# Will this change to a Trainium2 kernel pass its check?

The kernel runs 3 model parts in a row (persimmon, moonl, qwen317) on the 8 cores of one Trainium2 chip. It is written with Tile and Bass and kept as a source tree under src/, which a build step joins into one file. The check builds it, runs it in the instruction-level simulator with the race detector on, and compares the outputs with a reference. The source before the change passes.

## The change

~~~diff
--- a/src/common/consts.py
+++ b/src/common/consts.py
@@ -33,10 +33,12 @@
         for eps, tile in self.eps.items():
             nc.vector.memset(tile[:], eps)
         nc.vector.memset(self.ones[:], 1.0)
-    def rest(self, ctx):
+    def causal(self, ctx):
         g = ctx.nc.gpsimd
         g.memset(self.mask[:], 0.0)
         g.affine_select(self.mask[:], self.mask[:], pattern=[[-1, P]], compare_op=ALU.is_ge, fill=MASKED, base=0, channel_multiplier=1)
+    def picks(self, ctx):
+        g = ctx.nc.gpsimd
         g.memset(self.pick[:], 0.0)
         for r in range(CORES):
             g.affine_select(self.pick[:], self.pick[:], pattern=[[-1, OWN]], compare_op=ALU.not_equal, fill=1.0,
--- a/src/persimmon/attention.py
+++ b/src/persimmon/attention.py
@@ -48,7 +48,6 @@
         if n == 3:
             project.keep_v()
     with ctx.tc.manual_schedule(engines=ENGINES | {mybir.EngineType.Pool}):
-        ctx.const.rest(ctx)
         turned, normed = start.run(ctx, plan)
         loads.own_rows(ctx, plan)
         ctx.const.load_later(ctx)
@@ -56,6 +55,8 @@
     with ctx.tc.manual_schedule(engines={mybir.EngineType.PE}):
         for i in range(c.TILES):
             project = qkv.Project(ctx, plan, i + AHEAD, ps_qk, ps_v) if i + AHEAD < c.TILES else None
+            if i == c.TILES - AHEAD:
+                ctx.const.picks(ctx)
             for h in range(c.MY_HEADS):
                 n, ahead = 128 * (i + 1), i + AHEAD + 1
                 s = scores(ctx, plan, i, h, one_bank if n <= 512 else two_banks)
@@ -74,7 +75,7 @@
                 if h < 2 and ahead < c.TILES:
                     ln1.transpose(ctx, plan, ahead, normed[ahead], h, ps_ln, "act")
                 if h == 2 and ahead + 1 < c.TILES:
-                    normed[ahead + 1] = ln1.rows(ctx, plan, ahead + 1, ln1.moments(ctx, plan, ahead + 1), "gpsimd")
+                    normed[ahead + 1] = ln1.rows(ctx, plan, ahead + 1, ln1.moments(ctx, plan, ahead + 1), "act")
                 if project and len(turned_p) > 1:
                     mix_next()
                 if i >= c.TILES - 2:
--- a/src/persimmon/heads.py
+++ b/src/persimmon/heads.py
@@ -20,8 +20,8 @@
         nc.tensor.transpose(turned[:, k, :], by_column[:, k, :], ctx.const.ident[:count, :count])
     return turned
 def take_vectors(ctx, turned, first, at):
-    ctx.nc.vector.tensor_copy(ctx.const.cols(ROWS[first][0], 32).rearrange("p (n k) -> p n k", k=16),
-                              turned[:, :, at : at + 2].rearrange("p k n -> p n k"))
+    ctx.nc.scalar.copy(ctx.const.cols(ROWS[first][0], 32).rearrange("p (n k) -> p n k", k=16),
+                       turned[:, :, at : at + 2].rearrange("p k n -> p n k"))
 def spread_gains(ctx, plan, bank):
     nc, wide = ctx.nc, ctx.mem.bank("gains", [P, 2, c.HEAD], F32, bank)
     nc.tensor.matmul(wide[:], ctx.const.ones[0:1, :], plan.gain_row[:], start=True, stop=True)
--- a/src/persimmon/loads.py
+++ b/src/persimmon/loads.py
@@ -21,12 +21,14 @@
     plan.w_in = []
     for names, count in (("qk", 4), ("v", 2)):
         pieces, step = [], c.KT // count
+        plan.w_in.append(pieces)
         for n in range(count):
             w = ctx.tile(f"w_{names}_in", [P, len(names), step, c.MY_COLS], BF)
             ctx.stream.load(w, *((w[:, a], ctx.ins[f"persimmon_w_{name}"].rearrange("(p k) c -> p k c", p=P)[:, step * n : step * n + step, :])
                                  for a, name in enumerate(names)))
             pieces.append(w)
-        plan.w_in.append(pieces)
+            if names == "qk" and n == 0:
+                x(ctx, plan, (1,))
 def biases(ctx, plan):
     plan.b_qkv = ctx.tile("b_qkv", [1, 3, c.MY_COLS], BF)
     for n, name in enumerate("qkv"):
--- a/src/persimmon/start.py
+++ b/src/persimmon/start.py
@@ -16,11 +16,10 @@
     warm.pe(ctx, 6, plan.xs[0][0][:, :512], 3)
     moments = ln1.moments(ctx, plan, 0)
     heads.take_vectors(ctx, vectors, 0, 0)
-    nc.vector.tensor_copy(plan.b_col[:, :, 0:1], vectors[:, :, 1:2])
+    nc.scalar.copy(plan.b_col[:, :, 0:1], vectors[:, :, 1:2])
     normed[0] = ln1.rows(ctx, plan, 0, moments)
-    scale(QK, 0, 3, "act")
+    scale(QK, 0, 4, "act")
     ln1.transpose(ctx, plan, 0, normed[0], 0, ring, "act")
-    scale(QK, 3, 4, "act")
     moments = ln1.moments(ctx, plan, 1)
     ln1.transpose(ctx, plan, 0, normed[0], 1, ring, "dve")
     normed[1] = ln1.rows(ctx, plan, 1, moments)
@@ -30,17 +29,18 @@
     bias.blocks(range(4))
     first.blocks(QK, range(4))
     rows = heads.turn_rows(ctx, plan.raw_rows[:], 7)
+    heads.spread_gains(ctx, plan, 3)
     for half, on in enumerate(("act", "dve")):
         ln1.transpose(ctx, plan, 1, normed[1], half, ring, on)
+    heads.take_angles(ctx, plan, rows)
+    heads.tables(ctx, plan)
+    ctx.const.causal(ctx)
     for lo in (4, 8):
         bias.blocks(range(lo, lo + 4))
         first.blocks(QK, range(lo, lo + 4))
     scale(QK, 12, 16, "dve")
     heads.take_vectors(ctx, rows, 2, heads.SIDE)
-    heads.take_angles(ctx, plan, rows)
-    heads.spread_gains(ctx, plan, 3)
-    heads.tables(ctx, plan)
-    scale(V, 0, 6, "act")
+    scale(V, 0, 8, "dve")
     bias.blocks(range(12, 16))
     bias.finish("act")
     first.blocks(QK, range(12, 16))
@@ -50,18 +50,18 @@
     moments = ln1.moments(ctx, plan, 2)
     turned[0] = heads.norm_and_turn(ctx, plan, 0, first.qk)
     normed[2] = ln1.rows(ctx, plan, 2, moments, "act")
+    scale(V, 8, 16, "dve")
     second.blocks(QK, range(4, 16))
     second.bias(QK)
-    scale(V, 6, 16, "act")
     bias = qkv.Bias(ctx, plan, V, 6)
     bias.blocks(range(16))
     bias.finish("dve")
     turned[1] = heads.norm_and_turn(ctx, plan, 1, second.qk)
-    for half, on in enumerate(("act", "dve")):
-        ln1.transpose(ctx, plan, 2, normed[2], half, ring, on)
     first.blocks(V, range(16))
     first.bias(V)
     first.keep_v()
+    for half, on in enumerate(("act", "dve")):
+        ln1.transpose(ctx, plan, 2, normed[2], half, ring, on)
     qkv.transpose(ctx, plan, 0, turned[0], Banks(ctx, "turn", [7]))
     moments = ln1.moments(ctx, plan, 3)
     second.blocks(V, range(16))
--- a/src/schedule.py
+++ b/src/schedule.py
@@ -21,7 +21,6 @@
 def persimmon(ctx, plan, after):
     loads.x(ctx, plan, (0,), 2)
     loads.vectors(ctx, plan)
-    loads.x(ctx, plan, (1,))
     loads.qkv(ctx, plan)
     loads.x(ctx, plan, (2, 3, 4, 5))
     heads.load_rows(ctx, plan)
~~~

## Review

The diff splits the constant setup into causal and picks, moves a load and changes engines in the opening phase. Nothing has been read so far. Question: what does src/persimmon/start.py order before the change, and which tiles, banks and engines do its steps use?

~~~text
$ cat -n src/persimmon/start.py | sed -n '1,80p'
1	from src.common import warm
2	from src.common.arena import Banks
3	from src.common.types import BF, F32, P
4	from src.persimmon import config as c
5	from src.persimmon import heads, ln1, qkv
6	QK, V = 0, 1
7	def run(ctx, plan):
8	    nc, ring = ctx.nc, Banks(ctx, "ln1", [4, 5])
9	    ps_qk, ps_v = Banks(ctx, "qk", [0, 2]), Banks(ctx, "v", [1, 3])
10	    plan.w_qkv, plan.bias = ctx.tile("w_qkv", [P, 3, c.KT, c.MY_COLS], BF), ctx.tile("bias", [P, 3, c.MY_COLS], BF)
11	    plan.b_col = ctx.tile("b_col", [P, c.KT, 32], BF)
12	    nc.vector.memset(plan.b_col[:], 0.0)
13	    scale = lambda part, lo, hi, on: qkv.scale(ctx, plan, part, range(lo, hi), on)
14	    normed, turned = {}, {}
15	    vectors = heads.turn_rows(ctx, plan.rows[0:2, :], 7)
16	    warm.pe(ctx, 6, plan.xs[0][0][:, :512], 3)
17	    moments = ln1.moments(ctx, plan, 0)
18	    heads.take_vectors(ctx, vectors, 0, 0)
19	    nc.vector.tensor_copy(plan.b_col[:, :, 0:1], vectors[:, :, 1:2])
20	    normed[0] = ln1.rows(ctx, plan, 0, moments)
21	    scale(QK, 0, 3, "act")
22	    ln1.transpose(ctx, plan, 0, normed[0], 0, ring, "act")
23	    scale(QK, 3, 4, "act")
24	    moments = ln1.moments(ctx, plan, 1)
25	    ln1.transpose(ctx, plan, 0, normed[0], 1, ring, "dve")
26	    normed[1] = ln1.rows(ctx, plan, 1, moments)
27	    scale(QK, 4, 8, "act")
28	    scale(QK, 8, 12, "dve")
29	    first, bias = qkv.Project(ctx, plan, 0, ps_qk, ps_v), qkv.Bias(ctx, plan, QK, 6)
30	    bias.blocks(range(4))
31	    first.blocks(QK, range(4))
32	    rows = heads.turn_rows(ctx, plan.raw_rows[:], 7)
33	    for half, on in enumerate(("act", "dve")):
34	        ln1.transpose(ctx, plan, 1, normed[1], half, ring, on)
35	    for lo in (4, 8):
36	        bias.blocks(range(lo, lo + 4))
37	        first.blocks(QK, range(lo, lo + 4))
38	    scale(QK, 12, 16, "dve")
39	    heads.take_vectors(ctx, rows, 2, heads.SIDE)
40	    heads.take_angles(ctx, plan, rows)
41	    heads.spread_gains(ctx, plan, 3)
42	    heads.tables(ctx, plan)
43	    scale(V, 0, 6, "act")
44	    bias.blocks(range(12, 16))
45	    bias.finish("act")
46	    first.blocks(QK, range(12, 16))
47	    second = qkv.Project(ctx, plan, 1, ps_qk, ps_v)
48	    second.blocks(QK, range(4))
49	    first.bias(QK)
50	    moments = ln1.moments(ctx, plan, 2)
51	    turned[0] = heads.norm_and_turn(ctx, plan, 0, first.qk)
52	    normed[2] = ln1.rows(ctx, plan, 2, moments, "act")
53	    second.blocks(QK, range(4, 16))
54	    second.bias(QK)
55	    scale(V, 6, 16, "act")
56	    bias = qkv.Bias(ctx, plan, V, 6)
57	    bias.blocks(range(16))
58	    bias.finish("dve")
59	    turned[1] = heads.norm_and_turn(ctx, plan, 1, second.qk)
60	    for half, on in enumerate(("act", "dve")):
61	        ln1.transpose(ctx, plan, 2, normed[2], half, ring, on)
62	    first.blocks(V, range(16))
63	    first.bias(V)
64	    first.keep_v()
65	    qkv.transpose(ctx, plan, 0, turned[0], Banks(ctx, "turn", [7]))
66	    moments = ln1.moments(ctx, plan, 3)
67	    second.blocks(V, range(16))
68	    second.bias(V)
69	    second.keep_v()
70	    normed[3] = ln1.rows(ctx, plan, 3, moments, "act")
71	    return turned, normed
~~~

The diff also edits the attention driver in src/persimmon/attention.py, which has not been read so far. Question: where do the manual schedule blocks begin and end, and at which step of the loop would the picks constants now be written?

~~~text
$ cat -n src/persimmon/attention.py | sed -n '1,80p'
1	from concourse import mybir
2	from src.common import evac, softmax, turn, warm
3	from src.common.arena import Banks
4	from src.common.types import BF, CORES, ENGINES, F32, P
5	from src.persimmon import config as c
6	from src.persimmon import heads, ln1, loads, qkv, start
7	BEHIND, AHEAD = 2, 2
8	def scores(ctx, plan, i, h, ring):
9	    nc, n = ctx.nc, 128 * (i + 1)
10	    s = ring.next([P, max(n, 512)], F32)
11	    for a in range(0, n, 512):
12	        b = min(a + 512, n)
13	        nc.tensor.matmul(s[:, a:b], plan.qT[:, h, 128 * i : 128 * i + 128], plan.kT[:, h // 2, a:b], start=True, stop=b < n)
14	    nc.tensor.matmul(s[:, n - 128 : n], ctx.const.ident[:], ctx.const.mask[:], start=False, stop=True)
15	    return s
16	def turn_p(ctx, i, p, ps_t, on="act"):
17	    ps, pT = ps_t.next([P, c.TILES, P], BF), ctx.tile("pT", [P, c.TILES, P], BF)
18	    turn.blocks(ctx, ps, p, 0, i + 1)
19	    evac.copy(ctx, pT[:, : i + 1, :], ps[:, : i + 1, :], on=on)
20	    return pT
21	def mix(ctx, plan, i, heads, out):
22	    for k in range(i + 1):
23	        for h, pT in heads:
24	            lo = 64 * (h % 2)
25	            ctx.nc.tensor.matmul(out[lo : lo + 64, :], plan.v[:, k, 64 * h : 64 * h + 64], pT[:, k, :], start=k == 0, stop=k == i)
26	def run(ctx, plan, begin_next):
27	    nc = ctx.nc
28	    plan.qT, plan.kT = ctx.tile("qT", [P, c.MY_HEADS, c.TOKENS], BF), ctx.tile("kT", [P, c.PAIRS, c.TOKENS], BF)
29	    nc.vector.memset(plan.qT[:], 0.0)
30	    plan.v = ctx.tile("v", [P, c.TILES, c.MY_COLS], BF)
31	    plan.send = ctx.tile("mix_out", [P, CORES, c.PAIRS, c.TILES, 16], BF)
32	    plan.h = ctx.tile("h", [P, c.KT, c.TOKENS], BF)
33	    ps_qk, ps_v, ps_t, ps_m = (Banks(ctx, name, [bank]) for name, bank in (("qk", 0), ("v", 1), ("turn", 6), ("mix", 7)))
34	    ps_t2 = Banks(ctx, "turn", [0, 6])
35	    one_bank, two_banks, ps_ln = Banks(ctx, "s", [2, 3, 4]), Banks(ctx, "s2", [2, 4]), Banks(ctx, "ln1", [5])
36	    waiting, turned_p = [], []
37	    def turn_next(ring, on="act"):
38	        i, h, p = waiting.pop(0)
39	        turned_p.append((i, h, turn_p(ctx, i, p, ring, on)))
40	    def mix_next():
41	        (i, h, first), (_, _, second) = turned_p.pop(0), turned_p.pop(0)
42	        out = ps_m.next([P, P], F32)
43	        mix(ctx, plan, i, ((h, first), (h + 1, second)), out)
44	        evac.copy(ctx, plan.send[:, :, h // 2, i, :], out[:].rearrange("p (s j) -> p s j", j=16), on="dve")
45	    def after_quarter(project, n):
46	        if n == 1:
47	            turned[project.i] = heads.norm_and_turn(ctx, plan, project.i, project.qk)
48	        if n == 3:
49	            project.keep_v()
50	    with ctx.tc.manual_schedule(engines=ENGINES | {mybir.EngineType.Pool}):
51	        ctx.const.rest(ctx)
52	        turned, normed = start.run(ctx, plan)
53	        loads.own_rows(ctx, plan)
54	        ctx.const.load_later(ctx)
55	    ctx.stage()
56	    with ctx.tc.manual_schedule(engines={mybir.EngineType.PE}):
57	        for i in range(c.TILES):
58	            project = qkv.Project(ctx, plan, i + AHEAD, ps_qk, ps_v) if i + AHEAD < c.TILES else None
59	            for h in range(c.MY_HEADS):
60	                n, ahead = 128 * (i + 1), i + AHEAD + 1
61	                s = scores(ctx, plan, i, h, one_bank if n <= 512 else two_banks)
62	                p, one = ctx.tile("p", [P, c.TOKENS], BF), ctx.tile("one", [P, 4], F32)
63	                softmax.rows(ctx, p[:, :n], s[:, :n], one, nc.vector)
64	                waiting.append((i, h, p))
65	                if not project and len(turned_p) > 1:
66	                    mix_next()
67	                if len(waiting) > BEHIND:
68	                    turn_next(ps_t if project else ps_t2)
69	                if h == (2 if project else 1) and i + 1 < c.TILES:
70	                    qkv.transpose(ctx, plan, i + 1, turned[i + 1], ps_m)
71	                if project:
72	                    project.quarter(h)
73	                    after_quarter(project, h)
74	                if h < 2 and ahead < c.TILES:
75	                    ln1.transpose(ctx, plan, ahead, normed[ahead], h, ps_ln, "act")
76	                if h == 2 and ahead + 1 < c.TILES:
77	                    normed[ahead + 1] = ln1.rows(ctx, plan, ahead + 1, ln1.moments(ctx, plan, ahead + 1), "gpsimd")
78	                if project and len(turned_p) > 1:
79	                    mix_next()
80	                if i >= c.TILES - 2:
~~~

The constants file src/common/consts.py is where the diff splits the method rest, and it has not been read so far. Question: how are mask and pick allocated, and which other constants are loaded or written in this file?

~~~text
$ cat -n src/common/consts.py | sed -n '1,75p'
1	from src.common.stream import small
2	from src.common.types import ALU, BF, CORES, F32, MASKED, OWN, P
3	ROWS = [("persimmon_g_a", 16), ("persimmon_b_a", 16), ("persimmon_g_m", 16), ("persimmon_b_m", 16)]
4	LATER = [("moonl_g_a", 12), ("moonl_g_m", 12)]
5	BLOCKS = [("persimmon_b_up", 8), ("moonl_g_c", 3), ("qwen317_g_a", 16)]
6	COLS = sum(n for _, n in ROWS + LATER + BLOCKS)
7	class Consts:
8	    def __init__(self, ctx):
9	        self.ident = ctx.tile("ident", [P, P], BF)
10	        self.mask = ctx.tile("mask", [P, P], BF)
11	        self.ones = ctx.tile("ones", [P, P], BF)
12	        self.pick = ctx.tile("pick", [P, OWN], BF)
13	        self.pick_i = ctx.tile("pick_i", [P, 6, 6 * OWN], BF)
14	        self.vec, self.at, n = ctx.tile("vec", [P, COLS], F32), {}, 0
15	        for name, count in ROWS + LATER + BLOCKS:
16	            self.at[name] = n
17	            n += count
18	        self.raw = ctx.tile("vec_raw", [P, COLS], BF)
19	        self.eps = {eps: ctx.tile("eps", [P, 1], F32) for eps in (1e-5, 1e-6)}
20	    def _load(self, ctx, vectors, queue):
21	        first, count = self.at[vectors[0][0]], sum(n for _, n in vectors)
22	        for name, n in vectors:
23	            small(ctx, self.raw[:, self.at[name] : self.at[name] + n], ctx.ins[name].rearrange("(p k) -> p k", p=P), queue)
24	        return lambda: ctx.nc.vector.tensor_copy(self.vec[:, first : first + count], self.raw[:, first : first + count])
25	    def log_and_exp(self, ctx):
26	        ctx.nc.scalar.preload_act_table_set("natural_log_exp_and_others")
27	    def first(self, ctx):
28	        nc = ctx.nc
29	        self.log_and_exp(ctx)
30	        nc.gpsimd.memset(self.ident[:], 1.0)
31	        nc.gpsimd.affine_select(self.ident[:], self.ident[:], pattern=[[-1, P]], compare_op=ALU.is_equal,
32	                                fill=0.0, base=0, channel_multiplier=1)
33	        for eps, tile in self.eps.items():
34	            nc.vector.memset(tile[:], eps)
35	        nc.vector.memset(self.ones[:], 1.0)
36	    def rest(self, ctx):
37	        g = ctx.nc.gpsimd
38	        g.memset(self.mask[:], 0.0)
39	        g.affine_select(self.mask[:], self.mask[:], pattern=[[-1, P]], compare_op=ALU.is_ge, fill=MASKED, base=0, channel_multiplier=1)
40	        g.memset(self.pick[:], 0.0)
41	        for r in range(CORES):
42	            g.affine_select(self.pick[:], self.pick[:], pattern=[[-1, OWN]], compare_op=ALU.not_equal, fill=1.0,
43	                            base=-OWN * r, channel_multiplier=1)
44	        g.memset(self.pick_i[:], 0.0)
45	        for i in range(6):
46	            g.tensor_copy(self.pick_i[:, i, OWN * i : OWN * i + OWN], self.pick[:])
47	    def load_later(self, ctx):
48	        self.widen_later = self._load(ctx, LATER, "gpsimd")
49	        self.rows, n = ctx.tile("vec_rows", [sum(n for _, n in BLOCKS), P], BF), 0
50	        for name, blocks in BLOCKS:
51	            small(ctx, self.rows[n : n + blocks, :], ctx.ins[name].rearrange("(k p) -> k p", p=P), "gpsimd")
52	            n += blocks
53	    def later(self, ctx):
54	        nc, count = ctx.nc, sum(n for _, n in BLOCKS)
55	        self.widen_later()
56	        turned = ctx.mem.bank("vecT", [P, count], BF, 7)
57	        nc.tensor.transpose(turned[:], self.rows[:], self.ident[:count, :count])
58	        nc.vector.tensor_copy(self.vec[:, COLS - count :], turned[:])
59	    def col(self, name, k):
60	        n = self.at[name] + k
61	        return self.vec[:, n : n + 1]
62	    def cols(self, name, count):
63	        n = self.at[name]
64	        return self.vec[:, n : n + count]
~~~

Those lines showed start.run in a manual schedule that names Pool too (attention.py lines 50 to 54), mask written by rest at consts.py lines 38 to 39, and pick and pick_i at lines 40 to 46. Question: which banks, tiles and engines do turn_rows, take_vectors, spread_gains, take_angles and tables use?

~~~text
$ cat -n src/persimmon/heads.py | sed -n '1,80p'
1	from src.common import norms
2	from src.common.consts import ROWS
3	from src.common.stream import small
4	from src.common.types import ACT, ALU, AX, BF, F32, P
5	from src.persimmon import config as c
6	SIDE = 12
7	def load_rows(ctx, plan):
8	    plan.raw_rows = ctx.tile("first_rows", [SIDE + 2, c.WIDTH], BF)
9	    for n, name in enumerate(("cos", "sin")):
10	        small(ctx, plan.raw_rows[6 * n : 6 * n + 6, :], ctx.ins[f"persimmon_{name}"].rearrange("(i p) d -> i (p d)", p=P))
11	    for n, (name, _) in enumerate(ROWS[2:]):
12	        small(ctx, plan.raw_rows[SIDE + n : SIDE + n + 1, :], ctx.ins[name].unsqueeze(0))
13	    plan.gain_row = ctx.tile("gain_row", [1, 2, c.HEAD], BF)
14	    for n, name in enumerate(("g_qn", "g_kn")):
15	        small(ctx, plan.gain_row[:, n, :], ctx.ins[f"persimmon_{name}"].unsqueeze(0), "gpsimd")
16	def turn_rows(ctx, rows, bank):
17	    nc, count = ctx.nc, rows.shape[0]
18	    turned, by_column = ctx.mem.bank("rows", [P, 16, count], BF, bank), rows.rearrange("r (p k) -> r k p", k=16)
19	    for k in range(16):
20	        nc.tensor.transpose(turned[:, k, :], by_column[:, k, :], ctx.const.ident[:count, :count])
21	    return turned
22	def take_vectors(ctx, turned, first, at):
23	    ctx.nc.vector.tensor_copy(ctx.const.cols(ROWS[first][0], 32).rearrange("p (n k) -> p n k", k=16),
24	                              turned[:, :, at : at + 2].rearrange("p k n -> p n k"))
25	def spread_gains(ctx, plan, bank):
26	    nc, wide = ctx.nc, ctx.mem.bank("gains", [P, 2, c.HEAD], F32, bank)
27	    nc.tensor.matmul(wide[:], ctx.const.ones[0:1, :], plan.gain_row[:], start=True, stop=True)
28	    plan.gains = ctx.tile("gains", [P, 2, c.HEAD], BF)
29	    nc.scalar.mul(plan.gains[:, 0, :], wide[:, 0, :], c.SCALE)
30	    nc.scalar.copy(plan.gains[:, 1, :], wide[:, 1, :])
31	def take_angles(ctx, plan, turned):
32	    plan.cs = ctx.tile("cs", [P, 2, c.TILES, c.ROT], BF)
33	    ctx.nc.vector.tensor_copy(plan.cs[:], turned[:, :, :SIDE].rearrange("p d (n i) -> p n i d", n=2))
34	def tables(ctx, plan):
35	    g, gains = ctx.nc.gpsimd, plan.gains
36	    plan.table = ctx.tile("table", [P, c.TILES, 2, c.HEAD], F32)
37	    plan.swing = ctx.tile("swing", [P, c.TILES, 2, 2 * c.ROT], F32)
38	    swap = ctx.tile("gain_swap", [P, 2, 2, c.ROT], BF)
39	    g.tensor_scalar_mul(swap[:, :, 0, :], gains[:, :, 16:32], -1.0)
40	    g.tensor_copy(swap[:, :, 1, :], gains[:, :, 0:16])
41	    halves = lambda t: t.rearrange("p i n (a d) -> p i n a d", a=2)
42	    for n in range(2):
43	        shape = [P, c.TILES, 2, c.ROT]
44	        trig = lambda k: plan.cs[:, k].unsqueeze(2).broadcast_to(shape)
45	        factor = lambda t: t.unsqueeze(1).broadcast_to(shape)
46	        g.tensor_tensor(halves(plan.table[:, :, :, 0:32])[:, :, n], trig(0), factor(gains[:, n, 0:32].rearrange("p (a d) -> p a d", a=2)), ALU.mult)
47	        g.tensor_tensor(halves(plan.swing[:])[:, :, n], trig(1), factor(swap[:, n]), ALU.mult)
48	    g.tensor_copy(plan.table[:, :, :, 32:], gains[:, :, 32:].unsqueeze(1).broadcast_to([P, c.TILES, 2, 32]))
49	def norm_and_turn(ctx, plan, i, qk):
50	    nc = ctx.nc
51	    sq, qn, one = ctx.tile("sq", [P, 512], F32), ctx.tile("qn", [P, 512], F32), ctx.tile("stats", [P, 40], F32)
52	    tmp, out = ctx.tile("tmp", [P, 2, 256], F32), ctx.tile("turned", [P, 512], BF)
53	    by_head = lambda t: t.rearrange("p (h d) -> p h d", d=c.HEAD)
54	    flat = qk.rearrange("p a c -> p (a c)")
55	    nc.scalar.activation(sq[:], flat, ACT.Square)
56	    nc.vector.reduce_sum(one[:, 0:8], by_head(sq[:]), axis=AX.X)
57	    norms.inverse_root(ctx, one[:, 8:16], one[:, 0:8], c.EPS, 1.0 / c.HEAD)
58	    nc.vector.tensor_tensor(by_head(qn[:]), by_head(flat), one[:, 8:16].unsqueeze(2).broadcast_to([P, 8, c.HEAD]), ALU.mult)
59	    split = lambda t: t.rearrange("p (a h d) -> p a h d", a=2, d=c.HEAD)
60	    q4, o4 = split(qn[:]), split(out[:])
61	    wide = lambda t, a, b: t[:, i, :, a:b].unsqueeze(2).broadcast_to([P, 2, 4, b - a])
62	    u, t = (tmp[:, k, :].rearrange("p (a h d) -> p a h d", a=2, d=32) for k in range(2))
63	    nc.gpsimd.tensor_tensor(u, q4[:, :, :, 0:32], wide(plan.table, 0, 32), ALU.mult)
64	    nc.gpsimd.tensor_tensor(o4[:, :, :, 32:64], q4[:, :, :, 32:64], wide(plan.table, 32, 64), ALU.mult)
65	    nc.vector.tensor_tensor(t[:, :, :, 0:16], q4[:, :, :, 16:32], wide(plan.swing, 0, 16), ALU.mult)
66	    nc.vector.tensor_tensor(t[:, :, :, 16:32], q4[:, :, :, 0:16], wide(plan.swing, 16, 32), ALU.mult)
67	    nc.gpsimd.tensor_tensor(o4[:, :, :, 0:32], u, t, ALU.add)
68	    return out
~~~

The diff moves the call x(ctx, plan, (1,)) into the middle of the weight loads in src/persimmon/loads.py. Question: which stream slots do these loads take, in which order, and what does the function x need from plan?

~~~text
$ cat -n src/persimmon/loads.py | sed -n '1,70p'
1	import concourse.bass as bass
2	from src.common.stream import small
3	from src.common.types import BF, OWN, P
4	from src.persimmon import config as c
5	def x(ctx, plan, tiles, pieces=1):
6	    width = c.WIDTH // pieces
7	    for i in tiles:
8	        plan.xs[i] = [ctx.tile("x" if pieces == 1 else "x_half", [P, width], BF) for _ in range(pieces)]
9	        for n, tile in enumerate(plan.xs[i]):
10	            ctx.stream.load(tile, (tile[:], ctx.ins["persimmon_x"][128 * i : 128 * i + 128, width * n : width * n + width]))
11	def vectors(ctx, plan):
12	    plan.rows = ctx.tile("rows", [96, c.WIDTH], BF)
13	    for n, name in enumerate(("g_a", "b_a")):
14	        small(ctx, plan.rows[n : n + 1, :], ctx.ins[f"persimmon_{name}"].unsqueeze(0), "sync")
15	def own_rows(ctx, plan):
16	    pid = ctx.nc.gpsimd.partition_id()
17	    plan.x = ctx.tile("x_own", [c.MY_TOKENS, c.WIDTH], BF)
18	    for i in range(c.TILES):
19	        small(ctx, plan.x[OWN * i : OWN * i + OWN, :], ctx.ins["persimmon_x"][bass.ds(pid * OWN + 128 * i, OWN), :], "gpsimd")
20	def qkv(ctx, plan):
21	    plan.w_in = []
22	    for names, count in (("qk", 4), ("v", 2)):
23	        pieces, step = [], c.KT // count
24	        for n in range(count):
25	            w = ctx.tile(f"w_{names}_in", [P, len(names), step, c.MY_COLS], BF)
26	            ctx.stream.load(w, *((w[:, a], ctx.ins[f"persimmon_w_{name}"].rearrange("(p k) c -> p k c", p=P)[:, step * n : step * n + step, :])
27	                                 for a, name in enumerate(names)))
28	            pieces.append(w)
29	        plan.w_in.append(pieces)
30	def biases(ctx, plan):
31	    plan.b_qkv = ctx.tile("b_qkv", [1, 3, c.MY_COLS], BF)
32	    for n, name in enumerate("qkv"):
33	        small(ctx, plan.b_qkv[:, n, :], ctx.ins[f"persimmon_b_{name}"].unsqueeze(0), "gpsimd")
34	    small(ctx, plan.rows[32:33, :], ctx.ins["persimmon_b_o"].unsqueeze(0), "gpsimd")
35	    small(ctx, plan.rows[64:65, :], ctx.ins["persimmon_b_down"].unsqueeze(0), "gpsimd")
36	def columns(ctx, weight, name, shape, count, order):
37	    tiles = []
38	    for a in range(count):
39	        tile, width = ctx.tile(name, shape, BF), shape[-1]
40	        ctx.stream.rows(tile, ctx.ins[weight][:, width * a : width * a + width], order=order)
41	        tiles.append(tile)
42	    return tiles
43	def o(ctx, plan):
44	    plan.w_o = columns(ctx, "persimmon_w_o", "w_o", [P, c.KT, 512], 4, "(k p) c -> p k c")
45	def up(ctx, plan):
46	    plan.w_up = columns(ctx, "persimmon_w_up", "w_up", [P, c.KT, 512], 2, "(p k) c -> p k c")
47	def down(ctx, plan):
48	    plan.w_down = columns(ctx, "persimmon_w_down", "w_down", [P, c.HT, 512], 4, "(k p) c -> p k c")
~~~

The diff also drops one load from src/schedule.py, which drives the phases of the kernel. Question: in which order are the constants, the loads and the attention built, and where would pick be needed first?

~~~text
$ cat -n src/schedule.py | sed -n '1,80p'
1	from concourse import mybir
2	from src.common import exchange
3	from src.common.arena import Banks
4	from src.common.types import ENGINES
5	from src.moonl import attention as m_attention
6	from src.moonl import down as m_down
7	from src.moonl import latent
8	from src.moonl import loads as m_loads
9	from src.moonl import oproj as m_oproj
10	from src.moonl import query
11	from src.moonl import up as m_up
12	from src.moonl.plan import Plan as Moonl
13	from src.persimmon import attention, down, heads, ln1, ln2, loads, oproj, up
14	from src.persimmon import config as p
15	from src.persimmon.plan import Plan as Persimmon
16	from src.qwen317 import attention as q_attention
17	from src.qwen317 import heads as q_heads
18	from src.qwen317 import loads as q_loads
19	from src.qwen317 import out, take
20	from src.qwen317.plan import Plan as Qwen
21	def persimmon(ctx, plan, after):
22	    loads.x(ctx, plan, (0,), 2)
23	    loads.vectors(ctx, plan)
24	    loads.x(ctx, plan, (1,))
25	    loads.qkv(ctx, plan)
26	    loads.x(ctx, plan, (2, 3, 4, 5))
27	    heads.load_rows(ctx, plan)
28	    ctx.const.first(ctx)
29	    loads.biases(ctx, plan)
30	    loads.o(ctx, plan)
31	    attention.run(ctx, plan, oproj.begin(ctx, plan))
32	    loads.up(ctx, plan)
33	    loads.down(ctx, plan)
34	    ctx.stage()
35	    ctx.const.later(ctx)
36	    oproj.run(ctx, plan)
37	    ctx.stage()
38	    ln2.run(ctx, plan)
39	    ctx.stream.hold(plan.hg_arrived)
40	    m_loads.q(ctx, after)
41	    up.run(ctx, plan)
42	    m_loads.lift(ctx, after)
43	    ctx.stage()
44	    m_loads.tables(ctx, after)
45	    q_loads.masks(ctx, later := Qwen())
46	    q_loads.tables(ctx, later)
47	    finish = down.run(ctx, plan, lambda a: moonl_begins(ctx, plan, after, a), lambda a: load_ahead(ctx, plan, after, a))
48	    ctx.stage()
49	    return finish, later
50	def load_ahead(ctx, before, plan, a):
51	    if a:
52	        ctx.stream.hold(before.sent[a])
53	        m_loads.o(ctx, plan, a - 1)
54	    if a == 1:
55	        m_loads.turn_lift(ctx, plan)
56	def moonl_begins(ctx, before, plan, a):
57	    plan.y0 = before.y
58	    if a < latent.CHUNKS:
59	        latent.squares(ctx, plan, a)
60	    if a == latent.CHUNKS - 1:
61	        latent.norm(ctx, plan)
62	def moonl(ctx, plan, after, finish_before):
63	    latent.turn_own(ctx, plan)
64	    latent.project(ctx, plan)
65	    with ctx.tc.manual_schedule(engines={mybir.EngineType.PE}):
66	        query.run(ctx, plan, lambda: latent.turn_all(ctx, plan))
67	        finish_before()
68	    ctx.stream.hold(plan.lat_arrived)
69	    keys = [q_loads.keys(ctx, quarter) for quarter in range(4)]
70	    m_loads.mlp(ctx, plan)
71	    q_loads.weights(ctx, after)
72	    m_attention.run(ctx, plan)
73	    m_attention.lift(ctx, plan)
74	    ctx.stage()
75	    m_oproj.run(ctx, plan)
76	    ctx.stage()
77	    ring = Banks(ctx, "kT", [2, 3])
78	    for quarter in (0, 1):
79	        q_loads.turn_keys(ctx, after, quarter, keys[quarter], ring)
80	    ctx.stage()
~~~

The lines of consts.py showed that pick_i is copied from pick. Question: which lines of src/ read pick, pick_i or mask, or call rest, so that the moved writes can be ordered against them?

~~~text
$ grep -rnE 'const\.(pick|mask|rest)|pick_i|\.pick\b|\.rest\(|\.causal|\.picks' src
src/moonl/attention.py:18:    nc.tensor.matmul(s[:, n - 128 : n], plan.own[:].rearrange("p a j -> p (a j)"), ctx.const.mask[:], start=False, stop=True)
src/common/sums.py:8:        ctx.nc.tensor.matmul(y[rows, :], ctx.const.pick_i[:, i, rows], arrived(i), start=not begun and first[g] == i, stop=last[g] == i)
src/common/consts.py:12:        self.pick = ctx.tile("pick", [P, OWN], BF)
src/common/consts.py:13:        self.pick_i = ctx.tile("pick_i", [P, 6, 6 * OWN], BF)
src/common/consts.py:40:        g.memset(self.pick[:], 0.0)
src/common/consts.py:42:            g.affine_select(self.pick[:], self.pick[:], pattern=[[-1, OWN]], compare_op=ALU.not_equal, fill=1.0,
src/common/consts.py:44:        g.memset(self.pick_i[:], 0.0)
src/common/consts.py:46:            g.tensor_copy(self.pick_i[:, i, OWN * i : OWN * i + OWN], self.pick[:])
src/common/places.py:9:    "source": _const(9248, 96), "vec_rows": _const(1632, 256), "vec_raw": _const(1888, 256), "pick_i": _const(2848, 1152),
src/persimmon/attention.py:14:    nc.tensor.matmul(s[:, n - 128 : n], ctx.const.ident[:], ctx.const.mask[:], start=False, stop=True)
src/persimmon/attention.py:51:        ctx.const.rest(ctx)
~~~

The grep showed pick_i read in src/common/sums.py line 8 and mask in two attention files. The loads of x and of the weights go through ctx.stream, whose module is named at loads.py line 2. Question: which queues carry the loads, which semaphores or holds exist, and does the order of the load calls change the queue of each one?

~~~text
$ cat -n src/common/stream.py | sed -n '1,80p'
1	from concourse import mybir
2	from src.common.types import P
3	RING = 10
4	_SYNC = mybir.DependencyInfo(mybir.DependencyClass.Sync, mybir.DependencyReason.DATA)
5	class Stream:
6	    def __init__(self, ctx):
7	        self.ctx, self.behind, self.count = ctx, None, 0
8	        self.ring = [ctx.tc.alloc_semaphore(f"stream_{n}") for n in range(RING)]
9	    def hold(self, wait):
10	        self.behind = wait
11	    def load(self, tile, *pieces):
12	        tc, sem = self.ctx.tc, self.ring[self.count % RING]
13	        self.count += 1
14	        with tc.tile_critical(name=f"load_{self.count}", done={(sem, 16 * len(pieces)): [tile]}) as section:
15	            for out, in_ in pieces:
16	                self.ctx.nc.sync.dma_start(out=out, in_=in_).then_inc(sem, 16)
17	        if self.behind is not None:
18	            tc.add_manual_dep(section, self.behind.ins.name, _SYNC, reason="the exchange has the DMA engines")
19	    def rows(self, tile, weight, step=None, order="(p k) c -> p k c", view=None):
20	        source, view = weight.rearrange(order, p=P), tile if view is None else view
21	        count = source.shape[1]
22	        step = step or count
23	        self.load(tile, *((view[:, k : k + step, :], source[:, k : k + step, :]) for k in range(0, count, step)))
24	def small(ctx, out, in_, queue="scalar"):
25	    return getattr(ctx.nc, queue).dma_start(out=out, in_=in_)
~~~

Stream.py lines 11 to 18 give load number k the semaphore k modulo 10, on the sync queue, and Stream.load passes done with a semaphore and a count of 16 for each piece in line 14. Hazard list: reuse of a stream semaphore after the load order changed, bank 3 and bank 7 reuse, vec and b_col written by ACT, late pick_i, Pool order. Question: which pages in docs describe this section, its semaphores and their reuse, and the rule by which manual engines are ordered?

~~~text
$ grep -rnE 'tile_critical|manual_schedule|[Ss]emaphore race|same queue|FIFO|in order' docs
(library or docs, not printed)
~~~

The docs grep pointed to 02-tile.md line 140 on done counts. Question: what must the kernel itself order when two sections share one semaphore, and what is needed between their increments?

~~~text
$ cat -n docs/trainium-docs/programming-models/02-tile.md | sed -n '135,176p'
(library or docs, not printed)
~~~

Page 02-tile.md lines 147 and 157 say done values count from the section entry and an increment waits for the previous count, which closes ring reuse. The rule for manual engines has not been read. Question: what follows on manual order, and can a written order make a cycle?

~~~text
$ cat -n docs/trainium-docs/programming-models/02-tile.md | sed -n '178,235p'
(library or docs, not printed)
~~~

Page 02-tile.md line 184 says that manual regions keep data waits, and line 206 names a stop only for a slot freed later on the same engine. The earlier grep showed pick_i read in src/common/sums.py line 8. Question: which modules call sums, take_vectors or spread_gains, so that a reader of pick_i or a second caller would stand before the new write?

~~~text
$ grep -rnE 'sums|take_vectors|spread_gains|take_angles|heads\.tables|TILES =|KT =|stream\.(load|rows)|w_in\b' src
src/qwen317/config.py:5:KT = WIDTH // 128
src/qwen317/loads.py:10:    ctx.stream.load(plan.w_qkv, *((plan.w_qkv[:, :, lo:hi], ctx.ins[f"qwen317_w_{name}"].rearrange("(k p) c -> p k c", p=P))
src/qwen317/loads.py:12:    ctx.stream.rows(plan.w_o, ctx.ins["qwen317_w_o"], order="(k p) c -> p k c")
src/qwen317/loads.py:17:    ctx.stream.load(plan.v_past, *((plan.v_past[:, b : b + 8], cache(ctx, "v")[:, b : b + 8]) for b in (0, 8)))
src/qwen317/loads.py:20:    ctx.stream.load(k_past, (k_past[:], cache(ctx, "k")[:, 4 * quarter : 4 * quarter + 4]))
src/moonl/down.py:1:from src.common import order, sums
src/moonl/down.py:10:    plan.pipe, plan.ring, plan.sums = Pipeline(ctx, "m_down"), Banks(ctx, "m_down", (0, 2, 3)), Banks(ctx, "m_sum", [6, 7])
src/moonl/down.py:35:        y = plan.sums.next([n, 512], F32)
src/moonl/down.py:36:        sums.groups(ctx, y, lambda i: plan.arrived[i][:, a : a + 512], tiles, False)
src/moonl/config.py:6:TILES = TOKENS // 128
src/moonl/config.py:7:KT = WIDTH // 128
src/moonl/loads.py:10:    ctx.stream.rows(plan.w_kv, ctx.ins["moonl_w_kv"])
src/moonl/loads.py:11:    ctx.stream.rows(plan.w_q, ctx.ins["moonl_w_q"], 4, view=plan.w_q.rearrange("p k h e -> p k (h e)"))
src/moonl/loads.py:14:    ctx.stream.rows(plan.w_lift, ctx.ins["moonl_w_lift"], order="(k p) c -> p k c", view=plan.w_lift.rearrange("p k h e -> p k (h e)"))
src/moonl/loads.py:17:    ctx.stream.rows(tile, ctx.ins["moonl_w_o"][:, 512 * a : 512 * a + 512], order="(k p) c -> p k c")
src/moonl/loads.py:22:    ctx.stream.load(plan.w_gu, *((plan.w_gu[:, n], ctx.ins[f"moonl_w_{name}"].rearrange("(p k) c -> p k c", p=P))
src/moonl/loads.py:24:    ctx.stream.rows(plan.w_down, ctx.ins["moonl_w_down"], order="(k p) c -> p k c")
src/persimmon/down.py:1:from src.common import sums
src/persimmon/down.py:25:    sums.groups(ctx, y, lambda i: plan.arrived[a][:, i, :], range(c.TILES), True)
src/persimmon/config.py:6:TILES = TOKENS // 128
src/persimmon/config.py:7:KT = WIDTH // 128
src/persimmon/start.py:18:    heads.take_vectors(ctx, vectors, 0, 0)
src/persimmon/start.py:39:    heads.take_vectors(ctx, rows, 2, heads.SIDE)
src/persimmon/start.py:40:    heads.take_angles(ctx, plan, rows)
src/persimmon/start.py:41:    heads.spread_gains(ctx, plan, 3)
src/persimmon/start.py:42:    heads.tables(ctx, plan)
src/persimmon/loads.py:10:            ctx.stream.load(tile, (tile[:], ctx.ins["persimmon_x"][128 * i : 128 * i + 128, width * n : width * n + width]))
src/persimmon/loads.py:21:    plan.w_in = []
src/persimmon/loads.py:26:            ctx.stream.load(w, *((w[:, a], ctx.ins[f"persimmon_w_{name}"].rearrange("(p k) c -> p k c", p=P)[:, step * n : step * n + step, :])
src/persimmon/loads.py:29:        plan.w_in.append(pieces)
src/persimmon/loads.py:40:        ctx.stream.rows(tile, ctx.ins[weight][:, width * a : width * a + width], order=order)
src/persimmon/qkv.py:6:    step = c.KT // len(plan.w_in[part])
src/persimmon/qkv.py:7:    return plan.w_in[part][k // step][:, :, k % step, :]
src/persimmon/heads.py:22:def take_vectors(ctx, turned, first, at):
src/persimmon/heads.py:25:def spread_gains(ctx, plan, bank):
src/persimmon/heads.py:31:def take_angles(ctx, plan, turned):
~~~

The grep showed sums.groups in src/persimmon/down.py line 25 and src/moonl/down.py line 36, both outside attention.run. Not opened: the exchange module, the library's own scheduler code. Question: does the check on the changed kernel agree that every wait survives?

## Verdict

1. The change reorders loads and start steps, moves some copies to ACT and DVE, and writes pick and pick_i late.
2. Stream semaphores: w_qk_in piece 0 (count 32) now shares semaphore 2 with x tile 5 (count 16). The lines of 02-tile.md at 147 and 157 count from section entry and hold an increment until the previous count is complete. Closed.
3. Banks: gains take bank 3 after warm (start.py 16) and before second.v (47, first written at 67); bank 7 rows are read before the turn bank at 65. Closed.
4. vec and b_col on ACT: both are tiles, with waits added by Tile (02-tile.md 184). Closed.
5. pick_i: its reader, sums.py 8, is called from the two down files, after attention.run. The call of picks stands at i equal to c.TILES minus AHEAD, and AHEAD is 2 (attention.py 7), so it runs inside the loop. Closed.
6. Largest risk, a cycle: PE gains wait for gain_row, loaded before the region; ACT muls follow PE, Pool tables follow ACT and the DVE angles, mask follows tables and precedes scores. No backward wait was found; the scheduler code was not opened, so a likely pass.

Forecast: passes.

## The check

~~~text
tile_stack_persimmon_moonl_qwen317.py: 46 modules, 1676 lines
Relative error of output 0 in the simulator: 3.824e-03
Relative error of output 1 in the simulator: 5.258e-03
Relative error of output 2 in the simulator: 5.602e-03
1 passed
~~~

## What the pass rests on

The changed kernel passed, with relative errors of 3.824e-03, 5.258e-03 and 5.602e-03, so the forecast held. The moved spread_gains now stands between the first and second QK blocks of tile 0, and bank 3 keeps it off the open sums. Question: does the build still find an order if gains take bank 0, where first.qk has only its blocks 0 to 3 summed?

The choice of bank 3 lets the gains matmul run while bank 0 holds first.qk and bank 6 holds the bias sums. In bank 0, the first write of gains must wait for the last use of first.qk, which is in norm_and_turn(0) and follows first.blocks(QK) for blocks 4 to 15 and first.bias(QK). Those matmuls are written later on PE, whose order is manual, so PE would wait for its own later work. Tile's scheduler should stop the build with a deadlock.

~~~diff
--- a/src/persimmon/start.py
+++ b/src/persimmon/start.py
@@ -29,7 +29,7 @@
     bias.blocks(range(4))
     first.blocks(QK, range(4))
     rows = heads.turn_rows(ctx, plan.raw_rows[:], 7)
-    heads.spread_gains(ctx, plan, 3)
+    heads.spread_gains(ctx, plan, 0)
     for half, on in enumerate(("act", "dve")):
         ln1.transpose(ctx, plan, 1, normed[1], half, ring, on)
     heads.take_angles(ctx, plan, rows)
~~~

Deadlock at the build: Tile's scheduler reports that the gains tile in bank 0 waits for the release of the qk tile of first, whose remaining matmuls stand behind it on PE. The simulator does not start.

~~~text
tile_stack_persimmon_moonl_qwen317.py: 46 modules, 1676 lines
E   concourse.bass_interp.DeadlockException: Deadlock detected!
E   Tile w_o_201 (needed by I-5119, InstRemoteWaitInc from src/common/stream.py:14) is waiting for a slot of tag 'w_o_27' of pool 'arena' (bufs=1); live tiles on the bytes of that tag's free slots: w_qk_in_133, w_qk_in_139, w_qk_in_145.
E   Tile w_o_206 (needed by I-5124, InstRemoteWaitInc from src/common/stream.py:14) is waiting for a slot of tag 'w_o_28' of pool 'arena' (bufs=1); live tiles on the bytes of that tag's free slots: w_v_in_151, w_v_in_156.
E   Tile gains_344 (needed by I-345, InstMatmult from src/persimmon/heads.py:27) is waiting for a slot of tag 'gains_53' of pool 'banks' (bufs=1); live tiles on the bytes of that tag's free slots: qk_316.
E   If tiles on the same bytes must be live at the same time, give one of them other bytes, for example with offset= or a larger ring window.
Core 0 deadlocked waiting for tile slot w_o_201 (space=SB, bytes=2097152, tag=Some("w_o_27_arena_95")) in I-5119
Core 0 deadlocked waiting for tile slot w_o_206 (space=SB, bytes=2097152, tag=Some("w_o_28_arena_95")) in I-5124
Core 0 deadlocked waiting for tile slot gains_344 (space=PSUM, bytes=262144, tag=Some("gains_53_banks_98")) in I-345
(cores stuck: [0]; every core's waits and its program are in check.log)
1 failed
~~~

## Why

The changed kernel passed. In src/persimmon/start.py the moved spread_gains has its matmul write the PSUM tile gains in bank 3, while first.qk, in bank 0, still awaits its QK blocks 4 to 15, written later on PE in a manual schedule. With bank 0 instead, Tile's scheduler stopped the build: gains_344, needed by the matmul at heads.py line 27, waited for a slot on whose bytes qk_316 was live. That run bears out the choice of bank only. The runs do not isolate the reordered loads, the shared stream semaphore, the engine changes, the order on Pool, the later transposes of tile 2 or the late writes of pick and pick_i.

In these runs, a gains matmul written between the QK blocks of first held in bank 3 and deadlocked the build in first.qk's bank 0.

Read before the verdict: src/persimmon/start.py:1-80, src/persimmon/attention.py:1-80, src/common/consts.py:1-75, src/persimmon/heads.py:1-80, src/persimmon/loads.py:1-70, src/schedule.py:1-80, src/common/stream.py:1-80, docs/trainium-docs/programming-models/02-tile.md:135-176, docs/trainium-docs/programming-models/02-tile.md:178-235.
